# Will this change to a Trainium2 kernel pass its check?

The kernel runs 3 model parts in a row (internlm, longf, tinymoe) on the 8 cores of one Trainium2 chip. It is written with Tile and Bass and kept as a source tree under src/, which a build step joins into one file. The check builds it, runs it in the instruction-level simulator with the race detector on, and compares the outputs with a reference. The source before the change passes.

## The change

~~~diff
--- a/src/common/norms.py
+++ b/src/common/norms.py
@@ -10,17 +10,18 @@
     for n in range(parts):
         nc.vector.bn_stats(scratch[:, 6 * n : 6 * n + 6], z[:, n * size : (n + 1) * size])
     nc.vector.bn_aggr(out, scratch[:, : 6 * parts])
-def spread(nc, out, z, mean, root, shift):
-    nc.vector.scalar_tensor_tensor(shift, mean, -1.0, root, ALU.mult, ALU.mult)
-    nc.scalar.activation(out, z, FN.Identity, bias=shift, scale=root)
 def layer_norm(nc, out, z, gain, bias, eps, scratch, wide, half):
-    rows = z.shape[0]
+    rows, size = z.shape[0], z.shape[-1] // 2
     stats, mine, root, shift = (scratch[:rows, a:b] for a, b in ((0, 12), (12, 14), (14, 15), (15, 16)))
     row_stats(nc, mine, z, stats)
     inverse_root(nc, root, mine[:, 1:2], eps, half[:rows, :])
-    spread(nc, wide, z, mine[:, 0:1], root, shift)
-    nc.vector.tensor_tensor(wide, wide, gain, ALU.mult)
-    nc.vector.tensor_tensor(out, wide, bias, ALU.add)
+    nc.vector.scalar_tensor_tensor(shift, mine[:, 0:1], -1.0, root, ALU.mult, ALU.mult)
+    parts = [slice(n * size, (n + 1) * size) for n in range(2)]
+    for part in parts:
+        nc.scalar.activation(wide[:, part], z[:, part], FN.Identity, bias=shift, scale=root)
+    for part in parts:
+        nc.vector.tensor_tensor(wide[:, part], wide[:, part], gain[:, part], ALU.mult)
+        nc.vector.tensor_tensor(out[:, part], wide[:, part], bias[:, part], ALU.add)
 def layer_norm_pairs(nc, out, z, gain, bias, eps, scratch, wide, half):
     stats, mine, other, total = scratch[:, 0:6], scratch[:, 6:8], scratch[:, 8:10], scratch[:, 10:12]
     gap, square, var, root, mean, shift = (scratch[:, n : n + 1] for n in range(12, 18))
@@ -33,13 +34,14 @@
     nc.vector.scalar_tensor_tensor(var, total[:, 1:2], 0.5, square, ALU.mult, ALU.add)
     inverse_root(nc, root, var, eps, half)
     nc.vector.tensor_single_scalar(mean, total[:, 0:1], 0.5, ALU.mult)
-    spread(nc, wide, z, mean, root, shift)
+    nc.vector.scalar_tensor_tensor(shift, mean, -1.0, root, ALU.mult, ALU.mult)
+    nc.scalar.activation(wide, z, FN.Identity, bias=shift, scale=root)
     for h in range(2):
         rows, columns = slice(64 * h, 64 * h + 64), slice(z.shape[-1] * h, z.shape[-1] * (h + 1))
         nc.vector.tensor_tensor(wide[rows], wide[rows], gain[rows, columns], ALU.mult)
         nc.vector.tensor_tensor(out[rows], wide[rows], bias[rows, columns], ALU.add)
-def add_parts(nc, out, parts):
-    nc.vector.tensor_tensor(parts[:, 0:4, :], parts[:, 0:4, :], parts[:, 4:8, :], ALU.add)
-    nc.vector.tensor_tensor(parts[:, 0:2, :], parts[:, 0:2, :], parts[:, 2:4, :], ALU.add)
-    nc.vector.tensor_tensor(out, parts[:, 0, :], parts[:, 1, :], ALU.add)
+def add_parts(engine, out, parts):
+    engine.tensor_tensor(parts[:, 0:4, :], parts[:, 0:4, :], parts[:, 4:8, :], ALU.add)
+    engine.tensor_tensor(parts[:, 0:2, :], parts[:, 0:2, :], parts[:, 2:4, :], ALU.add)
+    engine.tensor_tensor(out, parts[:, 0, :], parts[:, 1, :], ALU.add)
 
--- a/src/longf/near.py
+++ b/src/longf/near.py
@@ -56,7 +56,7 @@
         copy(k.nc, engine, part[:], plan.near_down[:, columns])
         link.gather(parts[:], part[:], "R t c -> S t R c")
 def finish(k, plan):
-    for columns, parts in zip(COLUMNS, plan.near_parts):
-        add_parts(k.nc, plan.near_sum[:, columns], parts[:])
+    for columns, parts, engine in zip(COLUMNS, plan.near_parts, (k.nc.vector, k.nc.gpsimd)):
+        add_parts(engine, plan.near_sum[:, columns], parts[:])
     norm(k, plan, plan.near_y[:], plan.near_sum[:], "m")
 
--- a/src/longf/own.py
+++ b/src/longf/own.py
@@ -37,7 +37,7 @@
 def scatter_parts(link, plan):
     link.scatter(plan.parts[:], plan.part[:].rearrange("p r s t -> p r (s t)"), "R p S c -> S p R c")
 def finish(k, link, plan):
-    add_parts(k.nc, plan.total[:].rearrange("p s t -> p (s t)"), plan.parts[:])
+    add_parts(k.nc.vector, plan.total[:].rearrange("p s t -> p (s t)"), plan.parts[:])
     bank = k.lone.take("flip", [P, BLOCKS, P], BF16)
     for s in range(STEPS):
         h, b = divmod(s, BLOCKS)
--- a/src/longf/plan.py
+++ b/src/longf/plan.py
@@ -17,24 +17,25 @@
         self._near(k)
         self._own(k)
     def _attention(self, k):
-        s = k.area(WORK, WORK_END)
-        self.xT = s.ring("x2T", [P, STEPS, P], BF16, 2, "attn2")
+        s = k.area(EARLY, LATE)
+        self.weights = s.ring("weights2", [P, 3, P], BF16, 4, "attn2-crit2")
+        self.weightsT = s.ring("weights2T", [P, 3, P], BF16, 4, "attn2-crit2")
         self.qkv = s.take("qkv2", [P, TILES, QKV], BF16, "attn2-crit2")
         self.qkT = s.take("qk2T", [P, 2, TOKENS], BF16, "attn2-crit2")
+        s = k.area(WORK, WORK_END - 1760)
+        self.mix = s.take("mix2", [P, TOKENS], BF16, "attn2-ffn2")
+        self.mix_all = s.take("mix2_all", [P, CORES, OWN], BF16, "attn2-ffn2")
+        self.near_wide = s.take("near_wide", [NEAR, WIDTH], BF16, "crit2")
+        self.weighted, self.flipped = {}, {}
+    def _near(self, k):
+        s = k.area(LATE, LATE + 12_288)
+        self.xT = s.ring("x2T", [P, STEPS, P], BF16, 2, "attn2")
         self.small = s.ring("small2", [P, 4, HEADS], F32, 4, "attn2-crit2")
-        self.mix = s.take("mix2", [P, TOKENS], BF16, "attn2-ffn2")
         self.near_mix = s.take("near_mix", [P, NEAR], BF16, "attn2-crit2")
         self.near_mix_all = s.take("near_mix_all", [P, CORES, NEAR], BF16, "attn2-crit2")
-        self.mix_all = s.take("mix2_all", [P, CORES, OWN], BF16, "attn2-ffn2")
         self.near_mask = s.take("near_mask", [NEAR, NEAR_TILES * P], BF16, "attn2-crit2")
         self.picks = [s.take("pick", [P, NEAR], BF16, "attn2-crit2") for _ in range(2)]
         self.near_hidden = s.take("near_hidden", [P, HIDDEN_STEPS, NEAR], BF16, "crit2")
-        self.weighted, self.flipped = {}, {}
-    def _near(self, k):
-        s = k.area(EARLY, LATE)
-        self.weights = s.ring("weights2", [P, 3, P], BF16, 4, "attn2-crit2")
-        self.weightsT = s.ring("weights2T", [P, 3, P], BF16, 4, "attn2-crit2")
-        self.near_wide = s.take("near_wide", [NEAR, WIDTH], BF16, "crit2")
         self.near_mid = s.take("near_mid", [NEAR, WIDTH], BF16, "crit2")
         self.near_midT = s.take("near_midT", [P, STEPS, NEAR], BF16, "crit2")
         self.near_part = [s.take("near_part", [NEAR, width], BF16, "crit2") for width in NEAR_PARTS]
--- a/src/schedule.py
+++ b/src/schedule.py
@@ -44,7 +44,7 @@
         self.k.stream.load(loads, self.mark)
     def begin(self):
         self.load(loads1.first_loads(self.k, self.one))
-        self.connect([t[:] for t in self.one.mix_all + self.one.y_all], 2 * TILES1)
+        self.connect([t[:] for t in self.one.mix_all[:-1] + self.one.y_all[:-1]], 2 * (TILES1 - 1))
     def internlm(self):
         k, p = self.k, self.one
         return {
@@ -66,7 +66,8 @@
             tokens2.keep_rows(k, p, self.one, j)
             tokens2.flip_tokens(k, p, self.one, j)
         def near_links():
-            self.connect([t[:] for t in (p.near_mix_all, *p.near_parts)], 3, "near")
+            last = (self.one.mix_all[-1], self.one.y_all[-1])
+            self.connect([t[:] for t in (p.near_mix_all, *p.near_parts, *last)], 5, "near")
         def last_links():
             arrivals = (p.mix_all, p.midT_all, p.parts, self.three.parts, self.three.y_all)
             self.connect([t[:] for t in arrivals] + [p.y_rows[:, :]], 6, "last")
--- a/src/score.py
+++ b/src/score.py
@@ -4,19 +4,19 @@
 J20 T0 J21 K1 V0 J22 F3 S1 J23 R4 C
 J30 T1 J31 K2 V1 J32 F4 S2 J33
 J40 T2 J41 K3 V2 J42 S3 J43 y3 O1 T3
-K4 V3 g0 g1 g2 g3 S4 O2 O3 T4 V4 N
+K4 V3 O2 O0 S4 O3
 """
 CROSSING = """
-O0 X0 P0 H0 X1 P1 H1 O4 Q0 w0 y3
+X0 P0 H0 X1 P1 H1 Q0 N y2
 """
 LONGF = """
-X2 x1 U1@1 U2@1 U3@1 P2 H2 a0 n0 M B a1 a2 t0 v0 X3 P3 H3 y2
-n1 x2 E1@2 U4@2 U0@2 y4
-n2 n3 n4 w1 n5 t1 v1 w2 t2 v2 y2
-n6 Q1 w3 t3 v3 W o0
+X2 x1 U1@1 U2@1 U3@1 P2 H2 a0 n0 T4 a1 a2 V4 g0 g1
+n1 x2 E1@2 g2 g3 y2
+n2 n3 n4 n5 O4 B M w0 t0 v0 w1 X3 P3 H3 t1 v1
+n6 Q1 w2 x3 U4@3 U0@3 Y0@3 E2@3 w3 t2 v2 y4 t3 v3 W o0
 """
 TINYMOE = """
-m0 x3 Y0@3 E2@3 m1 L0 m2 A0 Y1 Y2 L1 D0 A1 E3 Y3 o1 L2 D1 A2 E4 Y4 o2 D2 L3 A3 D3
-u0 u1 u2 d0 d1 d2 d3 d4 d5 o3 L4 A4 D4 Z0 o4 Z1 Z2
+m0 m1 L0 m2 A0 Y1 Y2 L1 o1 D0 A1 E3 Y3 L2 o2 D1 A2 E4 Y4 D2
+u0 u1 u2 d0 d1 d2 d3 d4 d5 o3 L3 A3 D3 L4 A4 D4 Z0 o4 Z1 Z2
 """
 
--- a/src/tinymoe/plan.py
+++ b/src/tinymoe/plan.py
@@ -6,7 +6,7 @@
 PLACES = (
     (A, "attn1-moe", A + 2 * MATRIX, "attn1-moe"),
     (B, "load-moe", B + 2 * MATRIX, "load-moe"),
-    (C + MATRIX, "attn2-moe", C, "moe"),
+    (C + MATRIX, "ffn2-moe", C, "moe"),
     (A, "moe2", A + 2 * MATRIX, "moe2"),
     (B, "moe2", B + 2 * MATRIX, "moe2"),
 )
~~~

## Review

The change moves tiles between areas in src/longf/plan.py, reorders the score and shifts two links. What do the InternLM letters of the score run, and how are the links connected?

~~~text
$ cat -n src/schedule.py | sed -n '1,80p'
1	import re
2	from contextlib import ExitStack
3	from src import score
4	from src.common.exchange import exchange
5	from src.common.pe import keep_warm
6	from src.common.program import Program
7	from src.common.types import F32, P
8	from src.internlm import attention as attention1
9	from src.internlm import loads as loads1
10	from src.internlm import output as output1
11	from src.internlm import qkv as qkv1
12	from src.internlm import tokens as tokens1
13	from src.internlm.config import STEPS as STEPS1
14	from src.internlm.config import TILES as TILES1
15	from src.internlm.plan import Plan as Plan1
16	from src.longf import attention as attention2
17	from src.longf import loads as loads2
18	from src.longf import near, own
19	from src.longf import qkv as qkv2
20	from src.longf import tokens as tokens2
21	from src.longf.plan import Plan as Plan2
22	from src.tinymoe import experts as experts3
23	from src.tinymoe import loads as loads3
24	from src.tinymoe import output as output3
25	from src.tinymoe import tokens as tokens3
26	from src.tinymoe.plan import Plan as Plan3
27	QUARTER = STEPS1 // 4
28	class Schedule:
29	    def __init__(self, k):
30	        self.k, self.core, self.pool_core = k, k.nc.sync.partition_id(), k.nc.gpsimd.partition_id()
31	        self.one, self.two, self.three = Plan1(k), Plan2(k), Plan3(k)
32	        self.links = ExitStack()
33	        self.link = self.mark = None
34	        self.steps = self.internlm() | self.longf() | self.tinymoe()
35	    def connect(self, outs, sends, stream=None):
36	        self.links.close()
37	        self.link = self.links.enter_context(exchange(self.k.tc, outs, sends, stream))
38	    def play(self, words):
39	        for word in words.split():
40	            name, numbers, mark = re.fullmatch(r"([A-Za-z])(\d*)(?:@(\d+))?", word).groups()
41	            self.mark = mark and int(mark)
42	            self.steps[name](*map(int, numbers))
43	    def load(self, loads):
44	        self.k.stream.load(loads, self.mark)
45	    def begin(self):
46	        self.load(loads1.first_loads(self.k, self.one))
47	        self.connect([t[:] for t in self.one.mix_all + self.one.y_all], 2 * TILES1)
48	    def internlm(self):
49	        k, p = self.k, self.one
50	        return {
51	            "I": lambda: self.load(loads1.output_loads(k, p)),
52	            "R": lambda i: tokens1.statistics(k, p, i, self.pool_core),
53	            "F": lambda i: tokens1.flip_tokens(k, p, i),
54	            "G": lambda c: tokens1.fold_gain(k, p, c),
55	            "J": lambda i, q: qkv1.project(k, p, i, range(q * QUARTER, (q + 1) * QUARTER)),
56	            "K": lambda i: qkv1.flip_heads(k, p, i),
57	            "S": lambda i: attention1.weigh(k, p, i),
58	            "T": lambda i: attention1.flip_weights(k, p, i),
59	            "V": lambda i: attention1.mix_values(k, self.link, p, i),
60	            "O": lambda i: output1.project_out(k, self.link, p, i),
61	            "U": lambda i: output1.store_output(k, p, i),
62	        }
63	    def longf(self):
64	        k, p = self.k, self.two
65	        def flip_tokens(j):
66	            tokens2.keep_rows(k, p, self.one, j)
67	            tokens2.flip_tokens(k, p, self.one, j)
68	        def near_links():
69	            self.connect([t[:] for t in (p.near_mix_all, *p.near_parts)], 3, "near")
70	        def last_links():
71	            arrivals = (p.mix_all, p.midT_all, p.parts, self.three.parts, self.three.y_all)
72	            self.connect([t[:] for t in arrivals] + [p.y_rows[:, :]], 6, "last")
73	        group = attention2.near_group()
74	        tile = attention2.tile_group
75	        near_steps = (
76	            lambda: near.begin_projection(k, p, self.one),
77	            lambda: near.end_projection(k, p),
78	            lambda: near.flip_mid(k, p),
79	            lambda: near.lift(k, p),
80	            lambda: near.begin_lower(k, p),
~~~

The letters of LongFormer and TinyMoE are set past line 80 of src/schedule.py. How does the second half of the file turn the score into steps?

~~~text
$ cat -n src/schedule.py | sed -n '81,158p'
81	            lambda: near.lower(k, self.link, p),
82	            lambda: near.finish(k, p),
83	        )
84	        near_attention = (
85	            lambda: attention2.weigh(k, p, group),
86	            lambda: attention2.flip_weights(k, p, group),
87	            lambda: (attention2.mix_values(k, p, group, p.near_mix[:]), attention2.gather_near(self.link, p)),
88	        )
89	        own_steps = (
90	            lambda: attention2.scatter_own(self.link, p),
91	            lambda: own.project(k, p),
92	            lambda: own.gather_mid(k, self.link, p),
93	            lambda: own.scatter_parts(self.link, p),
94	            lambda: (own.finish(k, self.link, p), own.store_output(k, p)),
95	        )
96	        return {
97	            "x": lambda n: k.marks.mark(n),
98	            "C": lambda: k.consts.late(),
99	            "y": lambda n: keep_warm(k.nc, k.flips.take("warm", [P, 512], F32)[:], p.w_o[:, 0, 0:512], 2 * n),
100	            "N": lambda: near.constants(k, p),
101	            "g": lambda n: near.spread_norm(k, p, n),
102	            "X": flip_tokens,
103	            "P": lambda j: qkv2.project(k, p, j),
104	            "H": lambda j: qkv2.flip_heads(k, p, j),
105	            "Q": lambda n: (near_links, last_links)[n](),
106	            "q": lambda: self.load(loads2.head_loads(k, p, self.pool_core)),
107	            "b": lambda: self.load(loads2.bias_loads(k, p, self.core)),
108	            "r": lambda: self.load(loads2.row_loads(k, p)),
109	            "B": lambda: self.load(loads2.step_bias_loads(k, p)),
110	            "W": lambda: self.load(loads2.own_loads(k, p, self.core)),
111	            "w": lambda j: attention2.weigh(k, p, tile(j)),
112	            "t": lambda j: attention2.flip_weights(k, p, tile(j)),
113	            "v": lambda j: attention2.mix_values(k, p, tile(j), p.mix[:, j * 128 : (j + 1) * 128]),
114	            "a": lambda n: near_attention[n](),
115	            "n": lambda n: near_steps[n](),
116	            "o": lambda n: own_steps[n](),
117	            "u": lambda f: own.lift(k, p, f),
118	            "d": lambda s: own.lower(k, p, s),
119	        }
120	    def tinymoe(self):
121	        k, p = self.k, self.three
122	        rows = self.two.near_y[:]
123	        sums, hidden = {}, {}
124	        def lift(x):
125	            sums[x] = experts3.lift(k, p, x)
126	        def gate(x):
127	            hidden[x] = experts3.gate(k, p, x, sums[x])
128	        def lower(x):
129	            if x == 0:
130	                self.sums = experts3.output_banks(k)
131	            experts3.lower(k, p, x, hidden[x], self.sums)
132	        token_steps = (
133	            lambda: tokens3.flip_tokens(k, p, rows),
134	            lambda: tokens3.scales(k, p, rows),
135	            lambda: tokens3.factors(k, p),
136	        )
137	        last_steps = (
138	            lambda: (output3.partial(k, p, self.sums, rows), output3.scatter(self.link, p)),
139	            lambda: output3.gather(k, self.link, p),
140	            lambda: output3.store(k, p),
141	        )
142	        return {
143	            "M": lambda: self.load(loads3.small_loads(k, p)),
144	            "E": lambda x: self.load(loads3.lift_loads(k, p, x)),
145	            "Y": lambda x: self.load(loads3.lower_loads(k, p, x)),
146	            "m": lambda n: token_steps[n](),
147	            "L": lift,
148	            "A": gate,
149	            "D": lower,
150	            "Z": lambda n: last_steps[n](),
151	        }
152	def run(tc, ins, outs, stack):
153	    with tc.manual_schedule():
154	        s = Schedule(Program(tc, ins, outs, stack))
155	        s.begin()
156	        for words in (score.INTERNLM, score.CROSSING, score.LONGF, score.TINYMOE):
157	            s.play(words)
158	        s.links.close()
~~~

The change shows new areas in src/longf/plan.py. What does the whole file place in each area before the change?

~~~text
$ cat -n src/longf/plan.py | sed -n '1,70p'
1	from src.common.arena import D, Ring
2	from src.common.memory import BIASES, EARLY, GATHERED, LATE, WEIGHTS2, WORK, WORK_END, X_OWN, Y_ALL
3	from src.common.types import BF16, CORES, F32, P
4	from src.longf.config import HALF, HEADS, HIDDEN_STEPS, NEAR, NEAR_PARTS, NEAR_TILES, NORMS, OWN, QKV, ROWS, STEPS, TILES, TOKENS, WIDTH
5	class Plan:
6	    def __init__(self, k):
7	        a = k.arena
8	        s = k.area(WEIGHTS2, X_OWN)
9	        self.w_qkv = s.take("w2_qkv", [P, STEPS, QKV], BF16, "load-attn2")
10	        self.w_o = s.take("w2_o", [P, STEPS, WIDTH], BF16, "load-ffn2")
11	        self.w_up = s.take("w2_up", [P, STEPS, HIDDEN_STEPS * P], BF16, "load-ffn2")
12	        self.w_down = s.take("w2_down", [P, HIDDEN_STEPS, WIDTH], BF16, "load-ffn2")
13	        s = k.area(BIASES, WORK)
14	        self.rows = s.take("rows", [ROWS, WIDTH], BF16, "load-ffn2")
15	        self.b_up = s.take("b_up", [HIDDEN_STEPS, P], BF16, "load-ffn2")
16	        self._attention(k)
17	        self._near(k)
18	        self._own(k)
19	    def _attention(self, k):
20	        s = k.area(WORK, WORK_END)
21	        self.xT = s.ring("x2T", [P, STEPS, P], BF16, 2, "attn2")
22	        self.qkv = s.take("qkv2", [P, TILES, QKV], BF16, "attn2-crit2")
23	        self.qkT = s.take("qk2T", [P, 2, TOKENS], BF16, "attn2-crit2")
24	        self.small = s.ring("small2", [P, 4, HEADS], F32, 4, "attn2-crit2")
25	        self.mix = s.take("mix2", [P, TOKENS], BF16, "attn2-ffn2")
26	        self.near_mix = s.take("near_mix", [P, NEAR], BF16, "attn2-crit2")
27	        self.near_mix_all = s.take("near_mix_all", [P, CORES, NEAR], BF16, "attn2-crit2")
28	        self.mix_all = s.take("mix2_all", [P, CORES, OWN], BF16, "attn2-ffn2")
29	        self.near_mask = s.take("near_mask", [NEAR, NEAR_TILES * P], BF16, "attn2-crit2")
30	        self.picks = [s.take("pick", [P, NEAR], BF16, "attn2-crit2") for _ in range(2)]
31	        self.near_hidden = s.take("near_hidden", [P, HIDDEN_STEPS, NEAR], BF16, "crit2")
32	        self.weighted, self.flipped = {}, {}
33	    def _near(self, k):
34	        s = k.area(EARLY, LATE)
35	        self.weights = s.ring("weights2", [P, 3, P], BF16, 4, "attn2-crit2")
36	        self.weightsT = s.ring("weights2T", [P, 3, P], BF16, 4, "attn2-crit2")
37	        self.near_wide = s.take("near_wide", [NEAR, WIDTH], BF16, "crit2")
38	        self.near_mid = s.take("near_mid", [NEAR, WIDTH], BF16, "crit2")
39	        self.near_midT = s.take("near_midT", [P, STEPS, NEAR], BF16, "crit2")
40	        self.near_part = [s.take("near_part", [NEAR, width], BF16, "crit2") for width in NEAR_PARTS]
41	        s = k.area(D + 1536, GATHERED)
42	        self.norms = s.take("norms", [P, len(NORMS), WIDTH], BF16, "attn2-ffn2")
43	        s = k.area(GATHERED, GATHERED + 12_288)
44	        self.near_parts = [s.take("near_parts", [NEAR, CORES, width], BF16, "attn2-crit2") for width in NEAR_PARTS]
45	        s = k.area(Y_ALL, Y_ALL + 4096)
46	        self.near_sum = s.take("near_sum", [NEAR, WIDTH], F32, "crit2")
47	        s = k.area(WORK_END - 1760, WORK_END)
48	        self.near_y = s.take("near_y", [NEAR, WIDTH], BF16, "crit2-out")
49	        self.scratch = s.ring("scratch2", [P, 24], F32, 2, "crit2-ffn2")
50	    def _own(self, k):
51	        s = k.area(Y_ALL + 12_288, BIASES)
52	        self.part = s.take("part2", [P, CORES, STEPS, OWN], BF16, "ffn2")
53	        self.mid = s.take("mid2", [P, HALF], BF16, "ffn2")
54	        self.midT = s.take("mid2T", [P, STEPS, OWN], BF16, "ffn2")
55	        s = k.area(X_OWN, Y_ALL)
56	        self.sum = s.take("sum2", [P, HALF], F32, "ffn2")
57	        self.total = s.take("total2", [P, STEPS, OWN], BF16, "ffn2")
58	        s = k.area(WEIGHTS2, WEIGHTS2 + 4608)
59	        self.hidden = s.take("hidden2", [P, HIDDEN_STEPS, TOKENS], BF16, "ffn2-out")
60	        self.wide = s.take("wide2", [P, HALF], BF16, "ffn2-out")
61	        self.y = s.take("y2", [P, HALF], BF16, "ffn2-out")
62	        s = k.area(GATHERED + 12_288, GATHERED + 20_480)
63	        self.midT_all = s.take("mid2T_all", [P, CORES, STEPS, OWN], BF16, "attn2-ffn2")
64	        self.x_own = s.take("x2_own", [P, HALF], BF16, "attn2-ffn2")
65	        self.biases = s.take("biases", [P, HIDDEN_STEPS + STEPS], BF16, "attn2-ffn2")
66	        self.eighth = s.take("b_down_eighth", [P, STEPS], F32, "attn2-ffn2")
67	        s = k.area(D + 28_672, D + 36_864)
68	        self.parts = s.take("parts2", [P, CORES, STEPS * OWN], BF16, "attn2-ffn2")
69	        self.x_rows = k.nc.dram_tensor("x2_rows", [TOKENS, WIDTH], BF16)
70	        self.y_rows = k.nc.dram_tensor("y2_rows", [TOKENS, WIDTH], BF16)
~~~

The plan takes bounds such as EARLY, LATE, WORK and WORK_END from src/common/memory.py. What are the values of EARLY, LATE, WORK, WORK_END and GATHERED?

~~~text
$ cat -n src/common/memory.py | sed -n '1,11p'
1	from src.common.arena import C, D, END
2	from src.common.program import CONSTANTS_END
3	WEIGHTS2 = CONSTANTS_END
4	X_OWN = WEIGHTS2 + 23_040
5	Y_ALL = X_OWN + 2560
6	BIASES = Y_ALL + 5 * 4096
7	WORK = BIASES + 1792
8	WORK_END = END
9	EARLY = C
10	LATE = C + 12_288
11	GATHERED = D + 8192
~~~

The InternLM tiles live before and beside the moved LongFormer tiles. What does src/internlm/plan.py place, where and until which phase?

~~~text
$ cat -n src/internlm/plan.py | sed -n '1,39p'
1	from src.common.arena import A, C, D, Ring
2	from src.common.memory import BIASES, GATHERED, WORK, WORK_END, X_OWN, Y_ALL
3	from src.common.types import BF16, CORES, F32, P
4	from src.internlm.config import CHUNKS, COLUMNS, HEAD, QUERIES, STEPS, TILES, TURNED, WEIGHTS, WIDTH
5	ORDER = (1, 2, 3, 4, 0)
6	class Plan:
7	    def __init__(self, k):
8	        a = k.arena
9	        tiles = range(TILES)
10	        self.x = [a.sbuf("x", [P, WIDTH], BF16, C + 4096 * i, "load-attn1") for i in tiles]
11	        size, at, self.w = STEPS // CHUNKS, C + 20_480, []
12	        for c in range(CHUNKS):
13	            self.w.append([])
14	            for name, width in WEIGHTS:
15	                self.w[c].append(a.sbuf(name, [P, size, width], BF16, at, "load-attn1"))
16	                at += size * width * 2
17	        self.xT = Ring(a, "xT", [P, STEPS, P], BF16, D, 2, "attn1")
18	        self.mix_all = [a.sbuf("mix_all", [P, CORES, QUERIES, P], BF16, GATHERED + 4096 * i, "load-proj1") for i in tiles]
19	        self.w_o = a.sbuf("w_o", [P, CORES, QUERIES, COLUMNS], BF16, D + 28_672, "load-proj1")
20	        self.y = Ring(a, "y", [P, COLUMNS], BF16, D, 3, "proj1-attn2")
21	        self.x_own = a.sbuf("x_own", [P, TILES, COLUMNS], BF16, X_OWN, "load-proj1")
22	        self.y_all = [a.sbuf("y_all", [P, CORES, COLUMNS], BF16, Y_ALL + 4096 * ORDER.index(i), "load-attn2") for i in tiles]
23	        self.junk = Ring(a, "junk", [P, WIDTH], BF16, A + 24_576, 1, "load")
24	        s = k.area(WORK, WORK_END)
25	        self.gain = s.take("gain", [P, STEPS], BF16, "load-attn1")
26	        self.cos = s.take("cos", [P, TILES, HEAD // 2], BF16, "load-attn1")
27	        self.sin = s.take("sin", [P, TILES, HEAD // 2], BF16, "load-attn1")
28	        self.root = s.take("root", [P, TILES], F32, "load-attn1")
29	        self.mean_square = s.take("mean_square", [P, TILES], F32, "load-attn1")
30	        self.raw = s.ring("raw", [P, TURNED, HEAD], BF16, 1, "attn1")
31	        self.qk = s.ring("qk", [P, TURNED, HEAD], BF16, 1, "attn1")
32	        self.part = s.ring("part", [P, 2, TURNED, HEAD], BF16, 1, "attn1")
33	        self.qkT = s.take("qkT", [P, TILES, TURNED, P], BF16, "attn1")
34	        self.v = s.take("v", [P, TILES, HEAD], BF16, "attn1")
35	        self.weights = s.ring("weights", [P, TILES, P], BF16, 2, "attn1")
36	        self.weightsT = s.ring("weightsT", [P, TILES, QUERIES, P], BF16, 1, "attn1")
37	        self.small = s.ring("small", [P, 4, QUERIES], F32, 4, "attn1")
38	        self.mix = s.ring("mix", [P, QUERIES, P], BF16, 3, "attn1")
39	        self.flipped, self.projected, self.heads, self.weighted = {}, {}, {}, {}
~~~

The change alters one phase label in src/tinymoe/plan.py for the expert at C. What else does that plan place in the C and work areas?

~~~text
$ cat -n src/tinymoe/plan.py | sed -n '1,42p'
1	from src.common.arena import A, B, C, D
2	from src.common.memory import GATHERED, WORK, WORK_END, Y_ALL
3	from src.common.types import BF16, CORES, F32, P
4	from src.tinymoe.config import COLUMNS, EXPERTS, HIDDEN, HIDDEN_STEPS, SOURCE_WIDTH, STEPS, TOKENS, WIDTH
5	MATRIX = 12_288
6	PLACES = (
7	    (A, "attn1-moe", A + 2 * MATRIX, "attn1-moe"),
8	    (B, "load-moe", B + 2 * MATRIX, "load-moe"),
9	    (C + MATRIX, "attn2-moe", C, "moe"),
10	    (A, "moe2", A + 2 * MATRIX, "moe2"),
11	    (B, "moe2", B + 2 * MATRIX, "moe2"),
12	)
13	class Plan:
14	    def __init__(self, k):
15	        a = k.arena
16	        self.gate, self.up, self.down = [], [], []
17	        for lift, lift_life, lower, lower_life in PLACES:
18	            self.gate.append(a.sbuf("gate", [P, STEPS, HIDDEN], BF16, lift, lift_life))
19	            self.up.append(a.sbuf("up", [P, STEPS, HIDDEN], BF16, lift + MATRIX, lift_life))
20	            self.down.append(a.sbuf("down", [P, HIDDEN_STEPS, WIDTH], BF16, lower, lower_life))
21	        s = k.area(Y_ALL, Y_ALL + 12_288)
22	        self.hT = s.take("hT", [P, STEPS, TOKENS], BF16, "moe-moe2")
23	        self.root = s.take("root3", [P, TOKENS], F32, "moe-moe2")
24	        self.factor = s.take("factor", [P, EXPERTS, TOKENS], F32, "moe-moe2")
25	        self.gated = s.ring("gated", [P, HIDDEN_STEPS, TOKENS], F32, 2, "moe-moe2")
26	        self.lifted = s.ring("lifted", [P, HIDDEN_STEPS, TOKENS], F32, 2, "moe-moe2")
27	        self.hidden = s.ring("hidden3", [P, HIDDEN_STEPS, TOKENS], BF16, 2, "moe-moe2")
28	        s = k.area(WORK + 13_824, WORK_END - 1760)
29	        self.mean_square = s.take("mean_square3", [TOKENS, 1], F32, "moe")
30	        self.scale = s.take("scale3", [TOKENS, 1], F32, "moe")
31	        self.high = s.take("high", [TOKENS, 1], BF16, "moe")
32	        self.low = s.take("low", [TOKENS, 1], F32, "moe")
33	        self.scales = s.take("scales", [TOKENS, 2, TOKENS], BF16, "moe")
34	        self.junk = a.sbuf("junk3", [TOKENS, SOURCE_WIDTH], BF16, D, "moe")
35	        s = k.area(Y_ALL - 256, Y_ALL)
36	        self.gain = s.take("gain3", [P, STEPS // 2, 2], BF16, "attn2-moe2")
37	        self.gates = s.take("gates", [TOKENS, EXPERTS], BF16, "attn2-moe2")
38	        s = k.area(GATHERED, GATHERED + 12_288)
39	        self.parts = s.take("parts3", [TOKENS, CORES, COLUMNS], F32, "ffn2-out")
40	        self.y_all = s.take("y3_all", [TOKENS, CORES, COLUMNS], BF16, "ffn2-out")
41	        self.total = s.take("total3", [TOKENS, COLUMNS], BF16, "ffn2-out")
42	        self.part = a.sbuf("part3", [TOKENS, WIDTH], F32, C, "moe2-out")
~~~

The change moves O4 past near_links, and the schedule line 60 gives O the link and the InternLM plan. What does project_out read and write?

~~~text
$ cat -n src/internlm/output.py | sed -n '1,13p'
1	from src.common.pe import chain
2	from src.common.types import ALU, CORES, F32, P
3	from src.internlm.config import COLUMNS, QUERIES
4	def project_out(k, link, plan, i):
5	    out = k.outputs.take("proj", [P, COLUMNS], F32)
6	    heads = [(r, g) for r in range(CORES) for g in range(QUERIES)]
7	    chain(k.nc, out[:], [(plan.mix_all[i][:, r, g, :], plan.w_o[:, r, g, :]) for r, g in heads])
8	    y = plan.y.take()
9	    k.nc.vector.tensor_tensor(y[:], out[:], plan.x_own[:, i, :], ALU.add)
10	    link.gather(plan.y_all[i][:], y[:], "R t c -> S t R c")
11	def store_output(k, plan, i):
12	    rows = k.outs[0][i * P : (i + 1) * P, :]
13	    k.nc.sync.dma_start(out=rows, in_=plan.y_all[i][:].rearrange("t r c -> t (r c)"))
~~~

The score moves w0, t0, v0 and the near group. What do weigh, flip_weights and mix_values take in src/longf/attention.py, and which keys do they leave?

~~~text
$ cat -n src/longf/attention.py | sed -n '1,57p'
1	from dataclasses import dataclass
2	from src.common.evac import copy
3	from src.common.pe import chain, flip
4	from src.common.softmax import softmax
5	from src.common.types import BF16, F32, P
6	from src.longf.config import HEAD, HEADS, NEAR, NEAR_TILES, SCALE, TILES
7	@dataclass(frozen=True)
8	class Group:
9	    queries: slice
10	    count: int
11	    keys: range
12	def near_group():
13	    return Group(slice(1, 2 * NEAR, 2), NEAR, range(NEAR_TILES))
14	def tile_group(j):
15	    return Group(slice(j * P, (j + 1) * P), P, range(max(0, j - 1), min(TILES, j + 2)))
16	def masks(k, plan, group):
17	    if group.count == NEAR:
18	        return [(0, plan.near_mask)]
19	    own = group.queries.start // P
20	    return [(n * P, k.consts.since if key < own else k.consts.upto) for n, key in enumerate(group.keys) if key != own]
21	def score(k, plan, group, h):
22	    width = len(group.keys) * P
23	    out = k.scores.take("score2", [group.count, width], F32)
24	    mine = slice(h * HEAD, (h + 1) * HEAD)
25	    keys = plan.qkT[mine, 1, group.keys[0] * P : (group.keys[-1] + 1) * P]
26	    k.nc.tensor.matmul(out[:], lhsT=plan.qkT[mine, 0, group.queries], rhs=keys, start=True, stop=False)
27	    adds = masks(k, plan, group)
28	    for last, (at, mask) in enumerate(adds, 1):
29	        pair = (k.consts.ident[: group.count, : group.count], mask[:])
30	        chain(k.nc, out[:, at : at + mask.shape[-1]], [pair], start=False, stop=last == len(adds))
31	    return out
32	def weigh(k, plan, group):
33	    scores = [score(k, plan, group, h)[:] for h in range(HEADS)]
34	    tiles = plan.weighted[group] = [plan.weights.take() for _ in range(HEADS)]
35	    flat = [t[: group.count].rearrange("t j r -> t (j r)")[:, : len(group.keys) * P] for t in tiles]
36	    softmax(k.nc, flat, scores, SCALE, plan.small.take()[: group.count])
37	def flip_weights(k, plan, group):
38	    turned = []
39	    for h, engine in enumerate(("dve", "act")):
40	        bank = k.flips.take("flip", [P, len(group.keys), group.count], BF16)
41	        weights = plan.weighted[group][h]
42	        flip(k.nc, bank, [weights[: group.count, n, :] for n in range(len(group.keys))], k.consts.ident)
43	        turned.append(plan.weightsT.take())
44	        copy(k.nc, engine, turned[h][:, : len(group.keys), : group.count], bank[:])
45	    plan.weighted[group] = turned
46	def mix_values(k, plan, group, out):
47	    sums = k.sums.take("mix2", [P, group.count], F32)
48	    for h in range(HEADS):
49	        at = 2 * HEADS * HEAD + h * HEAD
50	        turned = plan.weighted[group][h]
51	        pairs = [(plan.qkv[:, key, at : at + HEAD], turned[:, n, : group.count]) for n, key in enumerate(group.keys)]
52	        chain(k.nc, sums[h * HEAD : (h + 1) * HEAD, :], pairs)
53	    copy(k.nc, "act", out, sums[:])
54	def gather_near(link, plan):
55	    link.gather(plan.near_mix_all[:], plan.near_mix[:], "R e t -> S e R t")
56	def scatter_own(link, plan):
57	    link.scatter(plan.mix_all[:], plan.mix[:], "R e (S t) -> S e R t")
~~~

The lines show a hazard: small2 moves into C+12288 upwards, gate[2] is placed at C+MATRIX, and the new score loads E2@3 before w3, which takes a small2 slot. A further hazard is O4 after Q0. Which lines in docs/ speak of offsets, overlaps and release?

~~~text
$ grep -rnE 'overlap|offset=|release' docs
(library or docs, not printed)
~~~

The load of expert 2 decides the other side of the hazard. Which tiles do lift_loads and lower_loads write?

~~~text
$ grep -rnE . src/tinymoe/loads.py
1:from src.common.stream import Load
2:from src.common.types import P
3:PIECES = 2
4:def small_loads(k, plan):
5:    yield Load(plan.gates, plan.gates[:], k.ins["tinymoe_gates"][:, :])
6:    yield Load(plan.gain, plan.gain[:], k.ins["tinymoe_g_m"][:].rearrange("(s p b) -> p s b", p=P, b=2), "gpsimd")
7:def pieces(tile, out, src):
8:    size = out.shape[1] // PIECES
9:    for c in range(PIECES):
10:        rows = slice(c * size, (c + 1) * size)
11:        yield Load(tile, out[:, rows, :], src[:, rows, :])
12:def lift_loads(k, plan, x):
13:    for name, tile in (("gate", plan.gate[x]), ("up", plan.up[x])):
14:        src = k.ins[f"tinymoe_w_{name}"][x, :, :].rearrange("(s p b) n -> p s (b n)", p=P, b=2)
15:        yield from pieces(tile, tile[:].rearrange("p (s b) n -> p s (b n)", b=2), src)
16:def lower_loads(k, plan, x):
17:    tile = plan.down[x]
18:    yield from pieces(tile, tile[:], k.ins["tinymoe_w_down"][x, :, :].rearrange("(s p) n -> p s n", p=P))
~~~

The grep in docs/ pointed to programming-models/02-tile.md, lines 48 to 61, where tiles with offsets may overlap and the first write of such a tile waits until every tile written before it on the same bytes has been used for the last time. What does the page say of a tile whose bytes another tile has written?

~~~text
$ cat -n docs/trainium-docs/programming-models/02-tile.md | sed -n '44,76p'
(library or docs, not printed)
~~~

Who reads gate[2] after w3?

~~~text
$ grep -rnE . src/tinymoe/experts.py
1:from src.common.pe import chain
2:from src.common.types import ALU, F32, FN, P
3:from src.tinymoe.config import BANK_COLUMNS, EXPERTS, HIDDEN_STEPS, STEPS, TOKENS, WIDTH
4:def lift(k, plan, x):
5:    sums = []
6:    for w in (plan.gate[x], plan.up[x]):
7:        bank = k.lifts.take("lift", [P, HIDDEN_STEPS, TOKENS], F32)
8:        for f in range(HIDDEN_STEPS):
9:            chain(k.nc, bank[:, f, :], [(w[:, s, f * P : (f + 1) * P], plan.hT[:, s, :]) for s in range(STEPS)])
10:        sums.append(bank)
11:    return sums
12:def gate(k, plan, x, sums):
13:    nc = k.nc
14:    gated, lifted, hidden = plan.gated.take(), plan.lifted.take(), plan.hidden.take()
15:    wide = [P, HIDDEN_STEPS, TOKENS]
16:    nc.vector.tensor_tensor(gated[:], sums[0][:], plan.root[:].unsqueeze(1).to_broadcast(wide), ALU.mult)
17:    nc.scalar.activation(gated[:], gated[:], FN.Silu)
18:    nc.vector.tensor_tensor(lifted[:], sums[1][:], plan.factor[:, x, :].unsqueeze(1).to_broadcast(wide), ALU.mult)
19:    nc.vector.tensor_tensor(hidden[:], gated[:], lifted[:], ALU.mult)
20:    return hidden
21:def lower(k, plan, x, hidden, sums):
22:    for f in range(HIDDEN_STEPS):
23:        for c, bank in enumerate(sums):
24:            columns = plan.down[x][:, f, c * BANK_COLUMNS : (c + 1) * BANK_COLUMNS]
25:            first, last = (x, f) == (0, 0), (x, f) == (EXPERTS - 1, HIDDEN_STEPS - 1)
26:            k.nc.tensor.matmul(bank[:], lhsT=hidden[:, f, :], rhs=columns, start=first, stop=last)
27:def output_banks(k):
28:    return [k.arena.psum("down3", [TOKENS, BANK_COLUMNS], F32, bank) for bank in (1, 6, 7)][: WIDTH // BANK_COLUMNS]
~~~

Line 48 of 02-tile.md says of tiles with offsets that a first write is held back until every earlier-written tile on the same bytes has been used for the last time; lift in experts.py reads gate[2] at L2. The slot hazard of small2 at w3 against gate[2] fires on the printed offsets and order.

## Verdict

1. The change moves small2 from WORK to the area at LATE = C+12288 (memory.py 10), where it holds four slots after x2T. gate[2] lies at C+MATRIX, C+12288 to C+24576, so both share bytes.
2. Before, small2 lay in WORK, clear of gate[2]. Now the score reads "w2 x3 U4@3 U0@3 Y0@3 E2@3 w3 t2": E2 writes gate[2], then w3 takes a small2 slot and passes it to softmax (attention.py 36).
3. By 02-tile.md 48 this first write waits for the last use of gate[2], the matmuls of L2 (experts.py 9). On the tensor queue t3 stands before L2, and t3 needs the weights of w3. w3 waits for L2, L2 for t3, t3 for w3: a cycle, likely reported as a deadlock at build.
4. M follows O4, so x_own is ordered: closed.

Forecast: deadlock.

## The check

~~~text
tile_stack_internlm_longf_tinymoe.py: 36 modules, 1149 lines
E   concourse.bass_interp.DeadlockException: Deadlock detected!
E   Tile small2_283_1567 (needed by I-1568, InstTensorReduce from src/common/softmax.py:5) is waiting for a slot of tag 'small2_283' (without tag= or offset=, a tile's tag is its name) of pool 'arena' (bufs=1); live tiles on the bytes of that tag's free slots: gate_82_196.
E   If tiles on the same bytes must be live at the same time, give one of them other bytes, for example with offset= or a larger ring window.
Core 0 deadlocked waiting for tile slot small2_283_1567 (space=SB, bytes=4096, tag=Some("small2_283_arena_97")) in I-1568
(cores stuck: [0]; every core's waits and its program are in check.log)
1 failed
~~~

## Finding the cause

The check printed the forecast deadlock, with one wait of the cycle: the slot of small2_283 needed at softmax.py line 5 is held by gate_82. Does the kernel pass once small2 lies in the area at EARLY, beside the weights rings that w3, t3 and v3 also use?

The message names small2_283, first written at src/common/softmax.py line 5, waiting for gate_82 on its bytes. The changed src/longf/plan.py places small2 at LATE + 3072 = C + 15360, four slots of 32 bytes, inside gate[2], which src/tinymoe/plan.py puts at C + 12288 for 12288 bytes. The changed score plays E2@3 before w3, so gate[2] is written first and the small2 slot of w3 must wait for L2, the last use of gate[2]. L2 stands behind t3 on the tensor queue, and t3 flips the weights that w3 makes, so the waits close a ring. The moved small2 line in _near and the earlier E2@3 in src/score.py set it off together; the phase labels do not see the score.

~~~diff
--- a/src/longf/plan.py
+++ b/src/longf/plan.py
@@ -22,6 +22,7 @@
         self.weightsT = s.ring("weights2T", [P, 3, P], BF16, 4, "attn2-crit2")
         self.qkv = s.take("qkv2", [P, TILES, QKV], BF16, "attn2-crit2")
         self.qkT = s.take("qk2T", [P, 2, TOKENS], BF16, "attn2-crit2")
+        self.small = s.ring("small2", [P, 4, HEADS], F32, 4, "attn2-crit2")
         s = k.area(WORK, WORK_END - 1760)
         self.mix = s.take("mix2", [P, TOKENS], BF16, "attn2-ffn2")
         self.mix_all = s.take("mix2_all", [P, CORES, OWN], BF16, "attn2-ffn2")
@@ -30,7 +31,6 @@
     def _near(self, k):
         s = k.area(LATE, LATE + 12_288)
         self.xT = s.ring("x2T", [P, STEPS, P], BF16, 2, "attn2")
-        self.small = s.ring("small2", [P, 4, HEADS], F32, 4, "attn2-crit2")
         self.near_mix = s.take("near_mix", [P, NEAR], BF16, "attn2-crit2")
         self.near_mix_all = s.take("near_mix_all", [P, CORES, NEAR], BF16, "attn2-crit2")
         self.near_mask = s.take("near_mask", [NEAR, NEAR_TILES * P], BF16, "attn2-crit2")
~~~

The kernel likely builds and passes. The EARLY area then holds 3072 + 3072 + 3072 + 2048 + 128 = 11392 of 12288 bytes, and down[2] on those bytes is loaded by Y2, which the score plays after v3. The early load of expert 2 stays in place.

~~~text
tile_stack_internlm_longf_tinymoe.py: 36 modules, 1149 lines
Relative error of output 0 in the simulator: 3.731e-03
Relative error of output 1 in the simulator: 7.224e-03
Relative error of output 2 in the simulator: 8.281e-03
1 passed
~~~

The fix was run again with one part left out at a time (lines of the changed kernel):
- src/longf/plan.py:25: needed; without it: E   AttributeError: 'longf_plan__Plan' object has no attribute 'small'
- src/longf/plan.py:33: needed; without it: E   concourse.bass_interp.DeadlockException: Deadlock detected!

## Why

In the changed src/longf/plan.py the ring small2 starts at C+15360, inside gate[2], which src/tinymoe/plan.py puts at C+12288 for 12288 bytes. The changed src/score.py plays E2@3, which loads gate[2], before w3, which takes a small2 slot. That slot waits for gate[2], last read by the matmuls of L2. L2 stands behind t3 on the tensor engine, and t3 needs the weights of w3. The build stopped, naming small2_283 and gate_82. With small2 in the EARLY area and the score as changed, the kernel passed; with the small2 line in _near left in, the deadlock returned. No run restored the old score order alone.

To carry away: the build failed where small2 shared bytes with gate[2] and w3 fell between E2 and L2, while the source before and the version that passed kept small2 off those bytes.

Read before the verdict: src/schedule.py:1-80, src/schedule.py:81-158, src/longf/plan.py:1-70, src/common/memory.py:1-11, src/internlm/plan.py:1-39, src/tinymoe/plan.py:1-42, src/internlm/output.py:1-13, src/longf/attention.py:1-57, docs/trainium-docs/programming-models/02-tile.md:44-76.
